# Will this change to a Trainium2 kernel pass its check?

The kernel runs 3 model parts in a row (pythia, phi, minicpm) on the 8 cores of one Trainium2 chip. It is written with Tile and Bass and kept as a source tree under src/, which a build step joins into one file. The check builds it, runs it in the instruction-level simulator with the race detector on, and compares the outputs with a reference. The source before the change passes.

## The change

~~~diff
--- a/src/common/packer.py
+++ b/src/common/packer.py
@@ -1,5 +1,5 @@
 from random import Random
-SEED, ROUNDS, TRIES, MORE = 129, 12, 4000, 4000
+SEED, ROUNDS, TRIES, MORE = 104, 12, 4000, 4000
 class Bundle:
     def __init__(self, slots):
         self.slots, self.first, self.last = slots, slots[0].first, slots[0].last
--- a/src/phi/up.py
+++ b/src/phi/up.py
@@ -83,20 +83,19 @@
     up(8, 10)
     turn(4)
     normalize(env, 8, 12)
-    beside.end()
-def run_mid(env):
+def run_mid(env, beside):
     env.stream.run("phi_mid_down_loads", down_loads(env, range(UP_DOWNS, MID_DOWNS)))
     env.stream.start(residual_loads(env), env.pool)
     spread_rows(env)
     convert_angles(env)
     env.pool.tensor_copy(out=env.bupf[:], in_=env.bup[:])
     project_up(env, 10, 12)
+    beside.at(12)
     normalize(env, 12, 16)
     project_up(env, 12, UP_CUTS[NORM_CUT][0])
-def run_norm(env, last_rows):
+    beside.end()
+def run_norm(env):
     normalize(env, 16, 20)
-    for step in last_rows:
-        step()
     project_up(env, 14, 18)
     project_up(env, 18, 20, by_feature=True)
     save_up(env)
--- a/src/pythia/plan.py
+++ b/src/pythia/plan.py
@@ -4,7 +4,7 @@
     D, FQ, FREE_DOWNS, FU, HANDED_ON, HC, HD, KD, NF, NT, OT, OW, PARTS, QKV_CUTS, ROT, SPLIT, T, UP_CUTS,
 )
 HEAD, ATTENTION, UP, DOWN, LATE, LAST, TAIL = (
-    "pythia.head", "pythia.attention", "pythia.up", "pythia.down", "pythia.late", "pythia.last", "phi.norm",
+    "pythia.head", "pythia.attention", "pythia.up", "pythia.down", "pythia.late", "pythia.last", "phi.mid",
 )
 STORED = "phi.qk"
 def some(name, first, end, shape):
--- a/src/schedule.py
+++ b/src/schedule.py
@@ -68,12 +68,13 @@
     enter, exchange, stream = program.arena.enter, program.exchange, program.stream
     enter("phi.up")
     stores, sums, rows = pythia_down.tail(one, two.x)
-    phi_up.run(two, Beside({0: [stores]}))
+    beside = Beside({0: [stores], 12: [sums, rows]})
+    phi_up.run(two, beside)
     enter("phi.mid")
-    phi_up.run_mid(two)
+    phi_up.run_mid(two, beside)
     enter("phi.norm")
     stream.run("phi_down_loads", phi_loads.down_loads(two, range(MID_DOWNS, JT)) + phi_loads.out_loads(two))
-    phi_up.run_norm(two, [sums, rows])
+    phi_up.run_norm(two)
     enter("phi.qk")
     exchange.settle_last()
     buffers = phi_exchanges.buffers(two) + minicpm_exchanges.buffers(three)
~~~

## Review

The diff moves the steps named sums and rows from run_norm in src/phi/up.py to turn 12 of a Beside object inside run_mid, and changes the TAIL phase to phi.mid. This look around the hunk asks in which order run calls turn and beside.at.

~~~text
$ cat -n src/phi/up.py | sed -n '1,80p'
1	from src.common.base import ALU
2	from src.common.evacuate import add, copy, gelu, multiply
3	from src.common.heads import angle_tables
4	from src.common.vectors import rows_to_all, sum_of_biases
5	from src.phi.attention import mask_constant
6	from src.phi.config import JT, KD, MID_DOWNS, NORM_CUT, P, TT, UP_CUTS, UP_DOWNS
7	from src.phi.loads import down_loads, residual_loads
8	from src.phi.norm import (
9	    constants, copy_gain_bias, normalize, rstd, scale_x, shift, spread_gain_bias, spread_stats, turn_x, xg,
10	)
11	UP_AT = [
12	    [(j // 3, j % 3 * (P + 2)) for j in range(JT - 1)] + [(5, 2 * P)],
13	    [(3 + j // 4, j % 4 * P) for j in range(JT - 2)] + [(5, 0), (5, P)],
14	]
15	def open_up(env):
16	    env.up_acc = [env.bank("up", [P, 512]) for _ in range(6)]
17	def project_up(env, k0, k1, by_feature=False):
18	    order = [(k, j) for k in range(k0, k1) for j in range(JT)]
19	    if by_feature:
20	        order.sort(key=lambda kj: kj[1])
21	    for k, j in order:
22	        w, at = env.cut("wup", UP_CUTS, k)
23	        w = w[:, at, :].rearrange("p (m j) -> p j m", j=JT)
24	        for tt in range(TT):
25	            bank, at = UP_AT[tt][j]
26	            n = P + 2 - 2 * tt
27	            first = k == 0 and (tt, j) in ((0, 0), (0, 3), (0, 6), (1, 0), (1, 4), (1, 8))
28	            env.pe.matmul(
29	                env.up_acc[bank][:, at : at + n], w[:, j, :], xg(env, k, k + 1)[:, 0, tt, 0:n], start=first, stop=k == KD - 1,
30	                skip_group_check=True,
31	            )
32	def save_up(env):
33	    z, acc = env.saved, env.up_acc
34	    for kind, i in ((0, 0), (1, 0), (0, 1), (1, 1), (0, 2)):
35	        if kind:
36	            out, src = z[:, 4 * i : 4 * i + 4, 1, 0:P], acc[3 + i][:].rearrange("p (j t) -> p j t", j=4)
37	        else:
38	            out, src = z[:, 3 * i : 3 * i + 3, 0, :], acc[i][:, 0 : 3 * (P + 2)].rearrange("p (j t) -> p j t", j=3)
39	        copy(env.act, out, src)
40	    copy(env.act, z[:, 8:, 1, 0:P], acc[5][:, 0 : 2 * P].rearrange("p (j t) -> p j t", j=2))
41	    copy(env.act, z[:, 9, 0, :], acc[5][:, 2 * P : 3 * P + 2])
42	def finish_up(env, j0, j1):
43	    z, n = env.saved, j1 - j0
44	    multiply(env.dve, z[:, j0:j1, :, 0:P], z[:, j0:j1, :, 0:P], rstd(env).unsqueeze(1).to_broadcast([P, n, TT, P]))
45	    add(env.dve, env.up_bias[:, j0:j1], z[:, j0:j1, 0, P + 1], env.bupf[:, j0:j1])
46	    for j in range(j0, j1):
47	        env.dve.scalar_tensor_tensor(
48	            out=z[:, j, :, 0:P], in0=shift(env), scalar=z[:, j, 0, P : P + 1], in1=z[:, j, :, 0:P],
49	            op0=ALU.mult, op1=ALU.add,
50	        )
51	        out = env.hid[:, j, :].rearrange("p (t c) -> p t c", t=TT)
52	        gelu(env, out, z[:, j, :, 0:P], env.up_bias[:, j : j + 1])
53	def spread_rows(env):
54	    rows_to_all(env, env.bqkv[:], env.biases[:, 0:3, :])
55	    rows_to_all(env, env.bout[:], env.biases[:, 3:5, :])
56	    sum_of_biases(env, env.bsum[:], env.bout[:, 0, :], env.bout[:, 1, :])
57	def convert_angles(env):
58	    angle_tables(env.pool, env.cos2, env.sin2, env.cos[:], env.sin[:])
59	def prepare(env):
60	    constants(env)
61	    mask_constant(env)
62	def ahead(env):
63	    turn_x(env, 0)
64	    spread_gain_bias(env)
65	    scale_x(env, 0)
66	def run(env, beside):
67	    def up(k0, k1, **by):
68	        project_up(env, k0, k1, **by)
69	        beside.at(k1)
70	    turn = lambda c: (turn_x(env, c), scale_x(env, c))
71	    beside.at(0)
72	    copy_gain_bias(env)
73	    open_up(env)
74	    up(0, 3)
75	    turn(1)
76	    up(3, 6)
77	    spread_stats(env)
78	    turn(2)
79	    normalize(env, 0, 4)
80	    up(6, 8)
~~~

run calls up, so beside.at follows each project_up with k1; run_mid as in the diff would call at(12) after project_up(10, 12). The schedule hunk passes stores, sums and rows from pythia_down.tail. This look, from the schedule hunk, asks what encloses it: which phases precede and follow, and what Beside, settle_last and enter stand next to.

~~~text
$ cat -n src/schedule.py | sed -n '1,80p'
1	from contextlib import ExitStack
2	from src.common import consts
3	from src.common.exchange import Block
4	from src.common.handover import hand_over
5	from src.common.program import Program
6	from src.common.stream import ROW
7	from src.common.weave import Beside
8	from src.minicpm import attention as minicpm_attention
9	from src.minicpm import exchanges as minicpm_exchanges
10	from src.minicpm import ffn as minicpm_ffn
11	from src.minicpm import keys as minicpm_keys
12	from src.minicpm import loads as minicpm_loads
13	from src.minicpm import mix as minicpm_mix
14	from src.minicpm import plan as minicpm_plan
15	from src.minicpm import queries as minicpm_queries
16	from src.phi import down as phi_down
17	from src.phi import exchanges as phi_exchanges
18	from src.phi import loads as phi_loads
19	from src.phi import plan as phi_plan
20	from src.phi import qkv as phi_qkv
21	from src.phi import up as phi_up
22	from src.phi.config import JT, MID_DOWNS, UP_DOWNS
23	from src.phi.norm import finish_stats, norm_stats
24	from src.pythia import attention as pythia_attention
25	from src.pythia import down as pythia_down
26	from src.pythia import head as pythia_head
27	from src.pythia import plan as pythia_plan
28	from src.pythia import sums as pythia_sums
29	from src.pythia import up as pythia_up
30	PLANS = {"common": consts.PLAN, "pythia": pythia_plan.PLAN, "phi": phi_plan.PLAN, "minicpm": minicpm_plan.PLAN}
31	def run(tc, ins, outs):
32	    with ExitStack() as stack:
33	        program = Program(stack, tc, PLANS)
34	        stack.enter_context(tc.manual_schedule())
35	        one, two, three = (program.layer(name, ins, out) for name, out in zip(("pythia", "phi", "minicpm"), outs))
36	        run_pythia(program, one, two)
37	        run_phi(program, one, two, three)
38	        run_minicpm(program, one, two, three)
39	        program.exchange.close()
40	        program.arena.finish()
41	def run_pythia(program, one, two):
42	    enter, exchange, stream = program.arena.enter, program.exchange, program.stream
43	    enter("pythia.head")
44	    pythia_head.run(one)
45	    enter("pythia.attention")
46	    pythia_attention.run(one)
47	    enter("pythia.up")
48	    pythia_up.run(one)
49	    stream.run("phi_first_loads", phi_loads.first_loads(two))
50	    enter("pythia.down")
51	    pythia_down.prepare(one)
52	    program.consts.prepare_late()
53	    phi_up.prepare(two)
54	    stream.run("phi_early_loads", phi_loads.early_loads(two))
55	    exchange.open(pythia_sums.block(one, two.x))
56	    beside = Beside({3: [lambda: norm_stats(two, 0)], 5: [lambda: norm_stats(two, 1), lambda: finish_stats(two)]})
57	    pythia_down.begin(one)
58	    arrived = pythia_down.section(one, 0, two.x, beside)
59	    enter("pythia.late")
60	    stream.run("phi_second_loads", phi_loads.second_loads(two), arrived)
61	    pythia_down.section(one, 1, two.x, beside)
62	    beside.end()
63	    pythia_down.last_tile(one)
64	    enter("pythia.last")
65	    stream.run("phi_third_loads", phi_loads.qkv_loads(two) + phi_loads.down_loads(two, range(UP_DOWNS)))
66	    pythia_down.last_tile_rest(one, lambda: phi_up.ahead(two))
67	def run_phi(program, one, two, three):
68	    enter, exchange, stream = program.arena.enter, program.exchange, program.stream
69	    enter("phi.up")
70	    stores, sums, rows = pythia_down.tail(one, two.x)
71	    phi_up.run(two, Beside({0: [stores]}))
72	    enter("phi.mid")
73	    phi_up.run_mid(two)
74	    enter("phi.norm")
75	    stream.run("phi_down_loads", phi_loads.down_loads(two, range(MID_DOWNS, JT)) + phi_loads.out_loads(two))
76	    phi_up.run_norm(two, [sums, rows])
77	    enter("phi.qk")
78	    exchange.settle_last()
79	    buffers = phi_exchanges.buffers(two) + minicpm_exchanges.buffers(three)
80	    exchange.open(Block(phi_exchanges.NAMES + minicpm_exchanges.NAMES, buffers, sent=0))
~~~

The schedule puts stores at turn 0 in phi.up and opens phi.mid and phi.norm before settle_last at line 78; Beside is imported at line 7 from src.common.weave. This look follows that import and asks whether at runs turn 12 if it follows turn 0, and what end asserts.

~~~text
$ cat -n src/common/weave.py | sed -n '1,40p'
1	class Woven:
2	    def __init__(self, steps=()):
3	        self.todo = list(steps)
4	    def add(self, steps):
5	        self.todo += steps
6	    def run(self, n=None):
7	        now, self.todo = self.todo[:n], self.todo[len(self.todo) if n is None else n :]
8	        for step in now:
9	            step()
10	class Beside:
11	    def __init__(self, steps):
12	        self.steps = dict(steps)
13	    def at(self, mark):
14	        for step in self.steps.pop(mark, ()):
15	            step()
16	    def end(self):
17	        assert not self.steps, f"no such marks: {sorted(self.steps)}"
~~~

The schedule takes stores, sums and rows from pythia_down.tail at line 70. This look asks where tail, TAIL, the phase names and the users of last rows are set across src, so that the bodies of sums and rows can be opened.

~~~text
$ grep -rnE 'def tail|TAIL|"phi\.(up|mid|norm|qk)"|settle_last|last_rows|LAST\b|STORED' src
src/pythia/down.py:98:def tail(env, x):
src/pythia/plan.py:6:HEAD, ATTENTION, UP, DOWN, LATE, LAST, TAIL = (
src/pythia/plan.py:7:    "pythia.head", "pythia.attention", "pythia.up", "pythia.down", "pythia.late", "pythia.last", "phi.norm",
src/pythia/plan.py:9:STORED = "phi.qk"
src/pythia/plan.py:16:    hold(UP, LAST, **some("wdn", FREE_DOWNS, NF, [P, D])),
src/pythia/plan.py:37:    hold(UP, LAST, **some("hid", FREE_DOWNS, NF, [P, T])),
src/pythia/plan.py:39:    hold(DOWN, LAST, **some("recv", HANDED_ON, NT - 1, [P, N_CORES, OT])),
src/pythia/plan.py:40:    hold(DOWN, TAIL, late=True, **some("recv", NT - 1, NT, [P, N_CORES, OT])),
src/pythia/plan.py:41:    hold(DOWN, STORED, late=True, **each("part", [[P, N_CORES, n, OW] for n in PARTS])),
src/pythia/plan.py:42:    hold(DOWN, STORED, late=True, **each("mine", [[P, OT]] * NT)),
src/pythia/plan.py:45:    hold(DOWN, TAIL, F32, late=True, xres=[P, NT, OT], two=[P, 2, OT]),
src/schedule.py:69:    enter("phi.up")
src/schedule.py:72:    enter("phi.mid")
src/schedule.py:74:    enter("phi.norm")
src/schedule.py:77:    enter("phi.qk")
src/schedule.py:78:    exchange.settle_last()
src/common/base.py:15:    "phi.up", "phi.mid", "phi.norm", "phi.qk", "phi.v", "phi.down", "phi.last",
src/common/arena.py:5:CAREFUL = "phi.up"
src/common/consts.py:4:FIRST, LAST = STAGES[0], STAGES[-1]
src/common/consts.py:6:    hold(FIRST, LAST, ident=[P, P], zeros=[P, 512]),
src/common/consts.py:7:    hold(FIRST, LAST, F32, identf=[P, P]),
src/common/exchange.py:61:    def settle_last(self):
src/phi/plan.py:7:FIRST, EARLY, LATE, BEFORE, UP, MID, NORM, QK, V, DOWN, LAST = (
src/phi/plan.py:9:    "phi.up", "phi.mid", "phi.norm", "phi.qk", "phi.v", "phi.down", "phi.last",
src/phi/plan.py:11:TAIL, TRAVEL, SCORES, SUMMED, STORED = (
src/phi/plan.py:20:        stream(stage, LAST, **some(f"{name}_a", first, end, [P, FIRST_PART * CW])),
src/phi/plan.py:62:    hold(QK, LAST, recvh=[HEAD, N_CORES, NL]),
src/phi/plan.py:65:    hold(LAST, SUMMED, select0=[P, 32], select1=[P, 32]),
src/phi/plan.py:70:    hold(LAST, SUMMED, partial1=[P, D]),
src/phi/plan.py:73:    hold(LAST, TRAVEL, late=True, head=[HEAD, NL]),
src/phi/plan.py:74:    hold(LAST, LAST, F32, two=[HEAD, 2, NL]),
src/phi/plan.py:76:    hold(SUMMED, STORED, late=True, mine1=[P, TW]),
src/phi/plan.py:85:    banks(LAST, LAST, sums1=(0, 6, 1)),
src/phi/up.py:96:def run_norm(env, last_rows):
src/phi/up.py:98:    for step in last_rows:
src/minicpm/mix.py:53:def run(env, last_sums, last_rows, behind_mix, behind_x2):
src/minicpm/mix.py:68:    last_rows(two_banks(env, "rows_before"))
src/minicpm/config.py:34:    TAIL=(3, 1), BEFORE_FETCH=(5, 8), MIX=(2, 10), X2=(0, 20), ACTIVATION=(2, 4), SHARES_LEAVE=(1, 8), SHARES=(1, 6),
src/minicpm/plan.py:8:    "phi.qk", "phi.v", "phi.down", "phi.last",
src/minicpm/attention.py:120:    warm_bank(env, *WARM["TAIL"])
~~~

weave.py lines 13-17 show at pops a mark in any order and end asserts that none is left. The grep places tail at src/pythia/down.py line 98 and TAIL at plan.py lines 40 and 45, on recv, xres and two. This look at tail asks what sums and rows are.

~~~text
$ cat -n src/pythia/down.py | sed -n '50,118p'
50	SECTIONS = (4, 6)
51	def begin(env):
52	    env.chunks, env.sent = Chunks(env), 0
53	def section(env, n, x, beside):
54	    arrived = None
55	    env.chunks.run(SECTIONS[n])
56	    if n == 0:
57	        sums.residuals(env)
58	    for n in range(env.sent, SECTIONS[n]):
59	        i = SENDS[n][0]
60	        sums.send(env, n)
61	        if SENDS[n + 1][0] != i:
62	            sums.settle(env)
63	        beside.at(n + 1)
64	        if n + 1 in SUMS:
65	            done = SUMS[n + 1]
66	            sums.add_group(env, done)
67	            if done < HANDED_ON:
68	                arrived = sums.hand_on(env, done, x)
69	    env.sent = n + 1
70	    return arrived
71	def last_tile(env):
72	    i, env.last = NT - 1, [env.bank("last", [P, N_CORES, OW]) for _ in range(NCH)]
73	    for j in range(2):
74	        for c in range(NCH):
75	            mix_product(env, env.last[c][:], i, j, c)
76	    for f in range(FREE_DOWNS - 1):
77	        for c in range(NCH):
78	            hidden_product(env, env.last[c][:], i, f, c)
79	    def fill():
80	        rest_products(env, {c: env.last[c][:] for c in range(NCH)}, i)
81	        return [hidden_product(env, env.last[c][:], i, f, c) for c in range(NCH)][-1]
82	    f = FREE_DOWNS - 1
83	    env.pipeline.alone(fill, [*env.last, env.mixR, env.wo[2], env.hid[f], env.wdn[f]], "pythia_last")
84	def last_tile_rest(env, ahead):
85	    i = NT - 1
86	    for f in range(FREE_DOWNS, NF - 2):
87	        for c in range(NCH):
88	            hidden_product(env, env.last[c][:], i, f, c)
89	    ahead()
90	    for n, (tile, c0, c1) in enumerate(SENDS):
91	        if tile == i:
92	            out = sums.part(env, n)
93	            for c in range(c0, c1):
94	                for f in (NF - 2, NF - 1):
95	                    hidden_product(env, env.last[c][:], i, f, c)
96	                copy(env.dve if c % 2 else env.act, out[:, :, c - c0, :], env.last[c][:])
97	            sums.send(env, n)
98	def tail(env, x):
99	    sums.to_root(env, HANDED_ON)
100	    return [
101	        lambda: sums.store_handed_on(env, x),
102	        lambda: sums.add_group(env, NT - 1),
103	        lambda: sums.to_root(env, NT - 1),
104	    ]
~~~

down.py lines 99-104 make sums the lambda add_group(env, NT - 1) and rows the lambda to_root(env, NT - 1), both from the module sums that schedule.py line 28 imports from src.pythia as pythia_sums. This look asks on which engines both run, which tiles they use, and which wait stands in front of the received rows.

~~~text
$ cat -n src/pythia/sums.py | sed -n '1,70p'
1	from src.common.exchange import Block, scatter_columns
2	from src.common.handover import Rows, hand_over
3	from src.common.partials import sum_cores
4	from src.common.stream import ROW
5	from src.common.vectors import add_to_residual, sum_of_biases
6	from src.pythia.config import HANDED_ON, NT, OW, P, PARTS, SENDS
7	def groups(env):
8	    env.rows = {i: Rows(env, f"rows{i}", i * P, P) for i in range(HANDED_ON, NT)}
9	    return [env.numbered("recv", i) for i in range(NT)]
10	def block(env, x):
11	    names = [*(f"sum{i}" for i in range(NT)), *(f"out{i}" for i in range(NT))]
12	    rows = [env.rows[i].dram[:, :] for i in env.rows]
13	    return Block(names, [*(t[:] for t in (*env.groups, x)), *rows], sent=NT, alternate=True)
14	def part(env, n):
15	    if n not in env.parts:
16	        env.parts[n] = env.fresh(f"part{n % len(PARTS)}")
17	    return env.parts[n][:, :, 0 : SENDS[n][2] - SENDS[n][1], :]
18	def residuals(env):
19	    sum_of_biases(env, env.bsum[:], env.b16[:, 0], env.b16[:, 1])
20	    for i in range(NT):
21	        add_to_residual(env, env.xres[:, i], env.x16[:, i], env.bsum[:])
22	def send(env, n):
23	    i, c0, c1 = SENDS[n]
24	    here = env.groups[i][:, :, c0 * OW : c1 * OW]
25	    scatter_columns(env.exchange, f"sum{i}", here, part(env, n).rearrange("p s c n -> p s (c n)"), arrive=False)
26	    if SENDS[n] is SENDS[-1] or SENDS[n + 1][0] != i:
27	        env.exchange.arrive(f"sum{i}", env.groups[i][:])
28	def add_group(env, i):
29	    sum_cores(env.dve, env.numbered("mine", i)[:], env.groups[i][:], env.xres[:, i], env.two, env.exchange.arrivals_only)
30	def hand_on(env, i, x):
31	    return hand_over(env, f"out{i}", x[:, i, :], env.numbered("mine", i)[:].unsqueeze(1))
32	def settle(env):
33	    env.exchange.settle()
34	    env.exchange.next_sent()
35	def to_root(env, i):
36	    rows, mine = env.rows[i], env.numbered("mine", i)[:]
37	    env.exchange.to_root([rows.route(env, f"out{i}", [mine], rows.by_column(0, mine.shape[1]))])
38	def store_handed_on(env, x):
39	    for i in range(HANDED_ON):
40	        env.exchange.store(env.sp, env.rank(env.sp), env.out[i * P : (i + 1) * P, :], x[:, i, :], row=ROW)
~~~

sums.py lines 28-37 put add_group on env.dve with recv, mine, xres and two, handing exchange.arrivals_only to sum_cores, and to_root on the exchange; line 13 builds the block with sent=NT and alternate=True. Open hazards: memory of recv, xres and two after phi.mid, arrival and sent counts, DVE order. This look asks which semaphores the exchange increments and waits on.

~~~text
$ cat -n src/common/exchange.py | sed -n '1,80p'
1	from contextlib import ExitStack
2	from concourse import bass
3	from src.common.base import ENG, GROUPS, N_CORES
4	from src.common.order import no_wait, wait_for
5	from src.common.routes import seats
6	class Block:
7	    def __init__(self, names, buffers, sent=1, alternate=False):
8	        self.names, self.buffers, self.sent, self.alternate = list(names), list(buffers), sent, alternate
9	class Exchange:
10	    def __init__(self, tc):
11	        self.tc, self.nc, self.stack, self.cc, self.waiting = tc, tc.nc, ExitStack(), None, ()
12	    def open(self, block):
13	        self.close()
14	        names = block.names
15	        self.cc = self.stack.enter_context(self.tc.collective(
16	            replica_groups=GROUPS, shared_outs=block.buffers, sems=len(names) + block.sent,
17	            alternate_barrier_sems=block.alternate,
18	        ))
19	        sems = list(self.cc.sems)
20	        self.sents = sems[len(names) :]
21	        self.slots = dict(zip(names, sems))
22	        self.coming, self.rooted = dict.fromkeys(names, 0), dict.fromkeys(names, 0)
23	        self.triggers, self.waiting = [], set(names)
24	        self.forget_sent()
25	    def close(self):
26	        assert not self.waiting, f"nobody waits for {sorted(self.waiting)}"
27	        self.stack.close()
28	        self.cc = None
29	    def forget_sent(self):
30	        self.sources, self.broadcasts, self.pieces = [], 0, 0
31	    @property
32	    def sent(self):
33	        return self.sents[0] if self.sents else None
34	    def settle(self, seat=None, blocking=False):
35	        assert seat or not self.pieces
36	        count = self.broadcasts * self.nc.gpsimd.remote_dma_broadcast_local_sem_inc
37	        count += self.pieces * seat.engines(seat.rank, 0) if seat and seat.rank else 0
38	        self.cc.wait_inc(self.sent, count, acquire_for_writing=self.sources, block_collective=blocking)
39	    def next_sent(self):
40	        self.sents.pop(0)
41	        self.forget_sent()
42	    def broadcast(self, name, parts, sizes=None, after=None, **word):
43	        for dst, mine in parts:
44	            self.coming[name] += self.cc.remote_dma_broadcast_einops(
45	                dst, mine, remote_sem=self.slots[name], local_sem=self.sent, sizes=sizes, **word
46	            )
47	            if after is not None:
48	                wait_for(self.tc, self.cc.last_trigger.ins, after, "less urgent")
49	            self.triggers.append(self.cc.last_trigger)
50	            self.sources.append(mine)
51	            self.broadcasts += 1
52	    def mark(self):
53	        return self.nc.gpsimd.nop()
54	    def send(self, name, seat, target, pairs):
55	        to, mask = seat.chip[target], seat.mask(seat.rank, target)
56	        for dst, mine in pairs:
57	            self.cc.remote_dma(
58	                dst, mine, remote_sem=self.slots[name], local_sem=self.sent, pid=to.pnc, routing_id=to.rid,
59	                dma_engine_mask=mask,
60	            )
61	    def settle_last(self):
62	        for seat in seats(self.tc, ENG.Pool):
63	            self.settle(seat, blocking=True)
64	    def to_root(self, routes):
65	        for name, pieces, _ in routes:
66	            self.rooted[name] += len(pieces(0))
67	            self.pieces += len(pieces(0))
68	            self.sources += [mine for _, mine in pieces(0)]
69	            self.waiting.remove(name)
70	        for seat in seats(self.tc, ENG.Pool):
71	            for name, pieces, buffer in routes:
72	                if seat.rank:
73	                    self.send(name, seat, 0, pieces(seat.rank))
74	                else:
75	                    engines = sum(seat.engines(r, 0) for r in range(1, N_CORES))
76	                    self.cc.wait_inc(self.slots[name], self.rooted[name] * engines, acquire=[buffer])
77	    def to_root_fused(self, name, pieces, buffer, inc):
78	        self.waiting.remove(name)
79	        for seat in seats(self.tc, ENG.Pool):
80	            to = seat.chip[0]
~~~

exchange.py line 21 gives each name its own semaphore, line 69 removes a name once, and lines 70-76 issue the sends or the root's wait_inc per seat of Pool; settle_last at lines 61-63 counts pieces also on Pool. These lines did not show arrivals_only. This look, on in that file, asks what arrivals_only waits for and how arrive counts.

~~~text
$ cat -n src/common/exchange.py | sed -n '80,135p'
80	            to = seat.chip[0]
81	            there = lambda dst: bass.Dst(dst, rid=to.rid, pnc=to.pnc, write_sem=self.slots[name].sem)
82	            self.cc.remote_dma_fused([
83	                bass.RemoteDMATransfer(dma_engine_mask=mask, srcs=[bass.Src(mine)], dsts=[there(dst)])
84	                for dst, mine, mask in pieces(seat.rank)
85	            ])
86	            if seat.rank == 0:
87	                self.cc.wait_inc(self.slots[name], inc, acquire=[buffer])
88	    def swap(self, name, pieces, buffer):
89	        self.waiting.remove(name)
90	        for seat in seats(self.tc, ENG.Pool):
91	            mate = seat.rank ^ 1
92	            self.send(name, seat, mate, pieces(seat.rank))
93	            self.cc.wait_inc(self.slots[name], seat.engines(mate, seat.rank), acquire=[buffer])
94	    def arrive(self, name, *buffers):
95	        self.waiting.remove(name)
96	        return self.cc.wait_inc(self.slots[name], self.coming.pop(name), acquire=list(buffers))
97	    def arrivals_only(self, reader):
98	        return no_wait(self.tc, reader, self.triggers, "the arrivals cover the data")
99	    def store(self, queue, rank, out, src, row=None):
100	        queue.dma_start(out=out, in_=src, cond=rank == 0, max_dma_last_dim=row)
101	def scatter_columns(exchange, name, recv, mine, arrive=True):
102	    exchange.broadcast(name, [(recv, mine)], rearrange="R p S n -> S p R n")
103	    return exchange.arrive(name, recv) if arrive else None
104	def scatter_rows(exchange, name, recv, mine, each, after=None):
105	    exchange.broadcast(name, [(recv, mine)], after=after, rearrange="R (S i) f -> S (R i) f", sizes={"i": each})
106	    return exchange.arrive(name, recv)
107	def gather_rows(exchange, name, recv, mine):
108	    exchange.broadcast(name, [(recv, mine)], repeat="R p f -> S (R p) f")
109	    return exchange.arrive(name, recv)
110	def gather_columns(exchange, name, recv, mine, runs):
111	    by_core = recv.rearrange("p (c r f) -> p c r f", c=runs, r=N_CORES)
112	    exchange.broadcast(name, [(by_core, mine)], repeat="R p c f -> S p c R f")
113	    return exchange.arrive(name, recv)
~~~

exchange.py lines 94-98 put the arrival wait in arrive, which sums.send calls at line 27, and arrivals_only only passes the DVE reader to no_wait over the triggers. So the memory of recv, xres and two after phi.mid weighs. The grep named CAREFUL in src/common/arena.py; this look asks how tiles are placed by stage.

~~~text
$ cat -n src/common/arena.py | sed -n '1,75p'
1	from math import prod
2	from src.common.base import BF16, F32, P, STAGES
3	from src.common.packer import pack
4	SBUF_BYTES = 212832
5	CAREFUL = "phi.up"
6	ALIGN = 32
7	N_BANKS = 8
8	BANK = 2048
9	SIZE = {BF16: 2}
10	class Stay:
11	    def __init__(self, name, first, last):
12	        self.name, self.first, self.last = name, STAGES.index(first), STAGES.index(last)
13	    def meets(self, other):
14	        return self.first <= other.last and other.first <= self.last
15	    def check(self, name, stage):
16	        assert self.first <= stage <= self.last, f"{name} has no place in {STAGES[stage]}"
17	class Slot(Stay):
18	    def __init__(self, name, shape, dtype, first, last, bufs, late, loaded):
19	        super().__init__(name, first, last)
20	        self.shape, self.dtype, self.bufs, self.late, self.loaded = shape, dtype, bufs, late, loaded
21	        self.offset, self.made, self.tile = 0, 0, None
22	    @property
23	    def step(self):
24	        return -(-prod(self.shape[1:]) * SIZE.get(self.dtype, 4) // ALIGN) * ALIGN
25	    @property
26	    def size(self):
27	        return self.step * self.bufs
28	    @property
29	    def end(self):
30	        return self.offset + self.size
31	class Banks(Stay):
32	    def __init__(self, name, first, last, numbers):
33	        super().__init__(name, first, last)
34	        self.numbers, self.taken = numbers if isinstance(numbers, tuple) else (numbers,), 0
35	        assert all(0 <= n < N_BANKS for n in self.numbers), name
36	    def next(self):
37	        self.taken += 1
38	        return self.numbers[(self.taken - 1) % len(self.numbers)]
39	    def of(self, i):
40	        self.taken += 1
41	        return self.numbers[i]
42	def hold(first, last, /, dtype=BF16, bufs=1, late=False, loaded=False, **shapes):
43	    return [Slot(name, shape, dtype, first, last, bufs, late, loaded) for name, shape in shapes.items()]
44	def stream(first, last, /, **shapes):
45	    return hold(first, last, loaded=True, **shapes)
46	def banks(first, last, /, **numbers):
47	    return [Banks(name, first, last, n) for name, n in numbers.items()]
48	def each(name, shapes):
49	    return {f"{name}{i}": shape for i, shape in enumerate(shapes)}
50	def by_cut(name, cuts, shape):
51	    return each(name, (shape(k1 - k0) for k0, k1 in cuts))
52	def find_cut(cuts, k):
53	    return next((i, k - k0) for i, (k0, k1) in enumerate(cuts) if k0 <= k < k1)
54	class Arena:
55	    def __init__(self, stack, tc, plans):
56	        stays = [(f"{layer}.{s.name}", s) for layer, plan in plans.items() for part in plan for s in part]
57	        self.slots = {name: s for name, s in stays if isinstance(s, Slot)}
58	        self.banks = {name: s for name, s in stays if isinstance(s, Banks)}
59	        assert len(self.slots) + len(self.banks) == len(stays), "a plan has a name twice"
60	        beyond, _ = pack(self.slots.values(), SBUF_BYTES, STAGES.index(CAREFUL))
61	        assert not beyond, f"{beyond} bytes have no place: {self.usage()}"
62	        self.sbuf = stack.enter_context(tc.sbuf_pool(name="arena", bufs=1))
63	        self.psum = stack.enter_context(tc.psum_pool(name="banks", bufs=1))
64	        self.stage = 0
65	    def enter(self, stage):
66	        assert STAGES.index(stage) >= self.stage, f"{stage} is over"
67	        self.stage = STAGES.index(stage)
68	    def make(self, name):
69	        s = self.slots[name]
70	        s.check(name, self.stage)
71	        offset = s.offset + s.made % s.bufs * s.step
72	        s.made += 1
73	        return self.sbuf.tile(s.shape, s.dtype, name=name.replace(".", "_"), offset=offset)
74	    def tile(self, name):
75	        s = self.slots.get(name)
~~~

arena.py line 60 packs by stage with a CAREFUL stage, line 71 starts from the packed offset, and line 73 hands the tile to the sbuf pool. These lines did not show what late frees. Since a new seed may move offsets, this grep over src, from no_wait in exchange.py, asks where waits are removed and where late, loaded and careful act.

~~~text
$ grep -rnE 'no_wait\(|wait_for\(|\.late\b|\.loaded\b|careful|CAREFUL|remove_dep|def sum_cores|def (run|start|load)\(self|release|NORM, ' src
src/pythia/down.py:38:    def run(self, sends):
src/pythia/plan.py:7:    "pythia.head", "pythia.attention", "pythia.up", "pythia.down", "pythia.late", "pythia.last", "phi.norm",
src/schedule.py:59:    enter("pythia.late")
src/common/partials.py:5:def sum_cores(engine, out, recv, start, two, reader=lambda inst: inst, four=None):
src/common/packer.py:7:        self.late, self.loaded = slots[0].late, slots[0].loaded
src/common/packer.py:14:        groups.setdefault((s.first, s.last, s.late, s.loaded) if s.size <= small else s, []).append(s)
src/common/packer.py:23:def _cost(a, b, careful):
src/common/packer.py:26:    if min(first.last, second.first) < careful - 1 or gap > 2:
src/common/packer.py:28:    return (0, 8, 4)[gap] if first.late else (0, 3, 1)[gap] if second.loaded else int(gap == 1)
src/common/packer.py:31:    def __init__(self, parts, room, careful):
src/common/packer.py:35:        near = [[(j, _cost(parts[i], parts[j], careful)) for j in n if not meets(parts[i], parts[j])] for i in n]
src/common/packer.py:99:def pack(slots, room, careful):
src/common/packer.py:101:    layout = Layout(parts, room, careful)
src/common/base.py:14:    "pythia.head", "pythia.attention", "pythia.up", "pythia.down", "pythia.late", "pythia.last",
src/common/arena.py:5:CAREFUL = "phi.up"
src/common/arena.py:20:        self.shape, self.dtype, self.bufs, self.late, self.loaded = shape, dtype, bufs, late, loaded
src/common/arena.py:60:        beyond, _ = pack(self.slots.values(), SBUF_BYTES, STAGES.index(CAREFUL))
src/common/stream.py:6:    def start(self, queue, most=None):
src/common/stream.py:21:    def run(self, name, loads, after=None, row=ROW):
src/common/stream.py:25:                wait_for(self.tc, self.tc.active_crit_inst, after, "stream gate")
src/common/stream.py:38:            wait_for(self.tc, self.tc.active_crit_inst, after, "stream gate")
src/common/stream.py:40:    def start(self, loads, queue=None):
src/common/order.py:2:def wait_for(tc, inst, after, reason):
src/common/order.py:5:def no_wait(tc, inst, others, reason):
src/common/weave.py:6:    def run(self, n=None):
src/common/exchange.py:48:                wait_for(self.tc, self.cc.last_trigger.ins, after, "less urgent")
src/common/exchange.py:98:        return no_wait(self.tc, reader, self.triggers, "the arrivals cover the data")
src/common/pipeline.py:13:    def run(self, steps, banks, engines, finished, name):
src/phi/plan.py:7:FIRST, EARLY, LATE, BEFORE, UP, MID, NORM, QK, V, DOWN, LAST = (
src/phi/plan.py:8:    "pythia.up", "pythia.down", "pythia.late", "pythia.last",
src/phi/plan.py:30:    stream(EARLY, NORM, **w_up(NORM_CUT, len(UP_CUTS))),
src/phi/plan.py:33:    hold(EARLY, NORM, late=True, cos=[P, TT, ROT], sin=[P, TT, ROT], bup=[P, JT]),
src/phi/plan.py:35:    hold(LATE, NORM, xg0=[P, KC, TT, P + 2]),
src/phi/plan.py:36:    hold(LATE, NORM, F32, gbf=[P, KD, 2]),
src/phi/plan.py:40:    hold(BEFORE, NORM, late=True, biases=[1, len(ROWS), NL]),
src/phi/plan.py:41:    hold(UP, NORM, late=True, bout=[P, 2, NL]),
src/phi/plan.py:42:    hold(UP, NORM, xg1=[P, KD - KC, TT, P + 2]),
src/phi/plan.py:43:    hold(UP, NORM, F32, scaled=[P, KC, T]),
src/phi/plan.py:44:    hold(UP, NORM, F32, 2, shifts=[P, KC, T]),
src/phi/plan.py:50:    hold(NORM, V, F32, saved=[P, JT, TT, P + 2]),
(42 lines in all)
~~~

The grep shows packer.py using late and loaded in groups and cost (lines 14 and 28), waits cut only through no_wait as printed, and wait_for in stream.py lines 25 and 38 for a gate. None of the printed lines contains release. This look, from schedule line 75, asks whether a load in phi.norm keeps its own tile waits.

~~~text
$ cat -n src/common/stream.py | sed -n '1,55p'
1	from src.common.order import wait_for
2	ROW = 2560
3	class Load:
4	    def __init__(self, tiles, pieces, row=None):
5	        self.tiles, self.pieces, self.row = tiles, pieces, row
6	    def start(self, queue, most=None):
7	        return [queue.dma_start(out=out, in_=in_, max_dma_last_dim=self.row or most) for out, in_ in self.pieces]
8	def load(tile, source, part=None, row=None):
9	    return Load([tile], [(tile[:] if part is None else part, source)], row)
10	def cut_loads(env, name, cuts, pieces, only=None, rows=None):
11	    numbers = range(len(cuts)) if only is None else only
12	    tiles = [(i, env.numbered(name, i)) for i in numbers]
13	    return [Load([tile], pieces(tile, *cuts[i]), rows and rows[i]) for i, tile in tiles]
14	def k_major(ap, **sizes):
15	    return ap[:, :].rearrange("(p k) f -> p k f", **sizes)
16	class Stream:
17	    RING = 10
18	    def __init__(self, tc):
19	        self.tc, self.queue = tc, tc.nc.sync
20	        self.sems = [tc.alloc_semaphore(f"weights{i}") for i in range(self.RING)]
21	    def run(self, name, loads, after=None, row=ROW):
22	        done, counts = {}, [0] * len(self.sems)
23	        with self.tc.tile_critical(name=name, done=done):
24	            if after is not None:
25	                wait_for(self.tc, self.tc.active_crit_inst, after, "stream gate")
26	            for item in loads:
27	                sem, n = self.sems.pop(0), counts.pop(0)
28	                if n:
29	                    self.queue.wait_ge(sem, n)
30	                for piece in item.start(self.queue, row):
31	                    piece.then_inc(sem, 16)
32	                    n += 16
33	                done[(sem, n)] = item.tiles
34	                self.sems.append(sem)
35	                counts.append(n)
36	    def wait(self, after):
37	        with self.tc.tile_critical(name="stream_gate", done={}):
38	            wait_for(self.tc, self.tc.active_crit_inst, after, "stream gate")
39	            self.queue.nop()
40	    def start(self, loads, queue=None):
41	        for item in loads:
42	            item.start(queue or self.queue)
~~~

stream.py lines 23-35 hold the loads in one tile_critical with ring semaphores, and no wait is removed there. The earlier grep lists phi/plan.py lines with NORM. This look asks which tiles begin in NORM, and so may take the bytes of recv, xres and two once these end in phi.mid.

~~~text
$ cat -n src/phi/plan.py | sed -n '7,66p'
7	FIRST, EARLY, LATE, BEFORE, UP, MID, NORM, QK, V, DOWN, LAST = (
8	    "pythia.up", "pythia.down", "pythia.late", "pythia.last",
9	    "phi.up", "phi.mid", "phi.norm", "phi.qk", "phi.v", "phi.down", "phi.last",
10	)
11	TAIL, TRAVEL, SCORES, SUMMED, STORED = (
12	    "minicpm.queries", "minicpm.travel", "minicpm.scores", "minicpm.mix", "minicpm.ffn",
13	)
14	def w_up(n0, n1):
15	    return dict(list(by_cut("wup", UP_CUTS, lambda n: [P, n, FL]).items())[n0:n1])
16	def some(name, first, end, shape):
17	    return {f"{name}{i}": shape for i in range(first, end)}
18	def both_parts(stage, name, first, end):
19	    return [
20	        stream(stage, LAST, **some(f"{name}_a", first, end, [P, FIRST_PART * CW])),
21	        stream(stage, TRAVEL, **some(f"{name}_b", first, end, [P, D - FIRST_PART * CW])),
22	    ]
23	BEHIND_BANKS = (3, 5)
24	PLAN = [
25	    stream(FIRST, UP, **w_up(0, FIRST_CUTS)),
26	    hold(EARLY, BEFORE, gain_bias=[2 * KS, DC]),
27	    hold(EARLY, MID, late=True, x=[P, TT, D]),
28	    stream(EARLY, UP, **w_up(FIRST_CUTS, MID_CUT)),
29	    stream(EARLY, MID, **w_up(MID_CUT, NORM_CUT)),
30	    stream(EARLY, NORM, **w_up(NORM_CUT, len(UP_CUTS))),
31	    stream(EARLY, QK, **some("wqk", 0, EARLY_QKS, [P, 2, KC, NL])),
32	    stream(LATE, QK, **some("wqk", EARLY_QKS, KS, [P, 2, KC, NL])),
33	    hold(EARLY, NORM, late=True, cos=[P, TT, ROT], sin=[P, TT, ROT], bup=[P, JT]),
34	    hold(EARLY, UP, F32, stats=[P, TT, KS * 6], eps=[P, 1]),
35	    hold(LATE, NORM, xg0=[P, KC, TT, P + 2]),
36	    hold(LATE, NORM, F32, gbf=[P, KD, 2]),
37	    hold(EARLY, V, F32, mask=[P, P]),
38	    hold(LATE, UP, F32, mv=[P, TT, 2], s32=[P, 2, TT]),
39	    hold(LATE, UP, parts0=[P, 2, TT], parts1=[P, 2, TT]),
40	    hold(BEFORE, NORM, late=True, biases=[1, len(ROWS), NL]),
41	    hold(UP, NORM, late=True, bout=[P, 2, NL]),
42	    hold(UP, NORM, xg1=[P, KD - KC, TT, P + 2]),
43	    hold(UP, NORM, F32, scaled=[P, KC, T]),
44	    hold(UP, NORM, F32, 2, shifts=[P, KC, T]),
45	    hold(UP, V, F32, cos2=[P, TT, 2, ROT], sin2=[P, TT, 2, ROT], spread=[P, 2, T], bupf=[P, JT]),
46	    hold(UP, V, bqkv=[P, 3, NL]),
47	    hold(UP, DOWN, xres=[P, TT, NL]),
48	    hold(UP, DOWN, F32, bsum=[P, NL]),
49	    stream(BEFORE, V, **each("wv", [[P, KC, NL]] * KS)),
50	    hold(NORM, V, F32, saved=[P, JT, TT, P + 2]),
51	    hold(UP, V, hT=[P, KD, T]),
52	    *both_parts(BEFORE, "wdown", 0, UP_DOWNS),
53	    *both_parts(MID, "wdown", UP_DOWNS, MID_DOWNS),
54	    *both_parts(NORM, "wdown", MID_DOWNS, JT),
55	    *both_parts(NORM, "wo", 0, 3),
56	    hold(QK, V, qk=[P, TT, 2 * HL, E], qkT=[E, 2 * HL, T]),
57	    hold(QK, V, F32, qk_full=[P, 2, NL], rot_a=[P, 2 * HL, 2 * ROT], rot_b=[P, 2 * HL, 2 * ROT]),
58	    hold(QK, V, F32, neg=[P, TT, HL], up_bias=[P, JT]),
59	    hold(QK, DOWN, F32, sums=[P, TT, HL]),
60	    hold(QK, DOWN, p0=[P, HL, P], p1=[P, HL, T], v=[P, TT, NL]),
61	    hold(QK, TRAVEL, hid=[P, JT, T]),
62	    hold(QK, LAST, recvh=[HEAD, N_CORES, NL]),
63	    hold(QK, TRAVEL, recv0=[P, D]),
64	    hold(QK, SUMMED, recv1=[P, D]),
65	    hold(LAST, SUMMED, select0=[P, 32], select1=[P, 32]),
66	    hold(DOWN, DOWN, pT=[P, HL, 3 * P], mix=[P, TT, 3 * P], mixT0=[P, 3, P]),
~~~

phi/plan.py lines 50, 54 and 55 show saved, the wdown tiles from MID_DOWNS on and the wo tiles beginning in NORM, so they may take the bytes of recv, xres and two. The readers now run in phi.mid, before any of these. The fit under seed 104 and the library's release of reused bytes were not read and stay open. The check is to show whether the changed kernel passes.

## Verdict

1. The change runs sums (add_group on DVE) and rows (to_root on Pool) at mark 12 in run_mid, ends the last recv, xres and two at phi.mid instead of phi.norm, and packs with seed 104.
2. Marks: weave.py lines 13-17 pop 0 in run and 12 in run_mid; end then finds none left. Closed.
3. Lifetime: add_group (down.py line 102, sums.py lines 28-29) uses recv, xres and two while the stage is still phi.mid; to_root (down.py line 103, sums.py lines 35-37) uses mine. mine stays until phi.qk (plan.py line 42), where settle_last counts its sends. phi/plan.py lines 50, 54 and 55 begin saved, the wdown tiles from MID_DOWNS on and wo in phi.norm, after the readers in program order. The release of reused bytes in the library was not read; likely ordered.
4. Arrival: arrive (exchange.py line 96) stands in sums.send in pythia.last, before both positions. arrivals_only hands the triggers to no_wait. Closed in the source order.
5. Counts: each name has its own semaphore (line 21); pieces of both to_root calls still meet one settle_last on Pool, in the same mutual order. Closed.
6. Blocking: the root's wait_inc, which has no block_collective, moves earlier, and the other cores' sends read mine, which add_group writes. A cycle is unlikely.
7. Weighing most: packing. arena.py line 61 refuses leftovers; the shorter lifetime eases phi.norm, yet the fit under seed 104 stays open. It likely fits.

Forecast: passes.

## The check

~~~text
tile_stack_pythia_phi_minicpm.py: 50 modules, 2892 lines
Relative error of output 0 in the simulator: 4.097e-03
Relative error of output 1 in the simulator: 6.069e-03
Relative error of output 2 in the simulator: 7.815e-03
1 passed
~~~

## What the pass rests on

The check passed with errors of 4.097e-03, 6.069e-03 and 7.815e-03. Two candidates remain: the arrival wait of exchange.py line 96, and the readers in phi.mid standing before the tiles of phi.norm. This grep in the Tile library asks where a tile placed at a given offset waits for, or releases, an earlier tile on the same bytes.

~~~text
$ grep -rnE 'overlap|offset=|def wait_inc|acquire|def release|released|manual_schedule' lib/concourse/tile.py
(library or docs, not printed)
~~~

The grep pointed to lib/concourse/tile.py lines 727-801 for wait_inc and to 629-681 for the collective, and did not show how a placed tile releases bytes. The reading of wait_inc asks what exactly later accesses wait for when acquire names the buffer, and what the reader loses if it is not named.

~~~text
$ cat -n lib/concourse/tile.py | sed -n '727,805p'
(library or docs, not printed)
~~~

For buffers that the peers wrote and that acquire names, the docstring of wait_inc in tile.py has this core's later reads and writes wait for the arrivals; so losing recv there would likely lose the order of its reader. arrivals_only goes to no_wait, and the look at src/common/order.py asks whether no_wait itself checks or cuts an edge.

~~~text
$ cat -n src/common/order.py | sed -n '1,20p'
1	from concourse import mybir
2	def wait_for(tc, inst, after, reason):
3	    sync = mybir.DependencyInfo(mybir.DependencyClass.Sync, mybir.DependencyReason.DATA)
4	    tc.add_manual_dep(inst, after.ins.name, sync, reason=reason)
5	def no_wait(tc, inst, others, reason):
6	    for other in others:
7	        tc.declare_no_dep(inst.ins, other.ins, reason=reason)
8	    return inst
~~~

arrivals_only hands its reader to no_wait, and add_group in sums.py line 29 hands arrivals_only to sum_cores, which the grep placed at src/common/partials.py line 5. This look asks which instruction of sum_cores reads recv and which of them goes through the reader argument.

~~~text
$ cat -n src/common/partials.py | sed -n '1,30p'
1	from src.common.base import N_CORES
2	from src.common.evacuate import add
3	def chunk_of(w, c, chunks):
4	    return w.rearrange("p (s c n) -> p c s n", s=N_CORES, c=chunks)[:, c]
5	def sum_cores(engine, out, recv, start, two, reader=lambda inst: inst, four=None):
6	    a, b = recv[:, 0:4, :] if four is None else four, two[:, :, 0 : recv.shape[2]]
7	    reader(add(engine, a, recv[:, 0:4, :], recv[:, 4:8, :]))
8	    reader(add(engine, b, a[:, 0:2, :], a[:, 2:4, :]))
9	    if start is None:
10	        add(engine, out, b[:, 0, :], b[:, 1, :])
11	    else:
12	        add(engine, b[:, 0, :], b[:, 0, :], b[:, 1, :])
13	        add(engine, out, b[:, 0, :], start)
14	def add_up(env, acc, parts, reader=lambda matmul: matmul, start=False):
15	    for i, part in enumerate(parts):
16	        reader(env.pe.matmul(acc, env.ident[:], part, start=start and i == 0, stop=True, skip_group_check=True))
~~~

order.py lines 5-8 show that no_wait calls declare_no_dep for each trigger, and partials.py lines 6-8 show that the first two adds of sum_cores go through it; the first reads the received bytes and writes its sum over half of them. The acquire of the arrivals names recv. What does the check report if the wait for the last tile names another buffer?

The arrival wait of sums.send names recv of the last tile in acquire, so the adds of sum_cores on DVE, now at mark 12 in phi.mid and thus earlier, wait for the peers' broadcasts. arrivals_only has no_wait declare no dependency of the first two adds on the triggers. If the wait for the last tile names the part tile that was sent instead, the semaphore and its count stay as they are, but the adds likely lose their order after the peers' writes to recv. The race detector should then report a race on recv.

~~~diff
--- a/src/pythia/sums.py
+++ b/src/pythia/sums.py
@@ -24,7 +24,7 @@
     here = env.groups[i][:, :, c0 * OW : c1 * OW]
     scatter_columns(env.exchange, f"sum{i}", here, part(env, n).rearrange("p s c n -> p s (c n)"), arrive=False)
     if SENDS[n] is SENDS[-1] or SENDS[n + 1][0] != i:
-        env.exchange.arrive(f"sum{i}", env.groups[i][:])
+        env.exchange.arrive(f"sum{i}", env.groups[i][:] if i < NT - 1 else part(env, n))
 def add_group(env, i):
     sum_cores(env.dve, env.numbered("mine", i)[:], env.groups[i][:], env.xres[:, i], env.two, env.exchange.arrivals_only)
 def hand_on(env, i, x):
~~~

The build likely goes through and the run fails with a data race (RaceCondition) between a peer's remote write to pythia_recv of the last tile and the DVE add that reads it on the receiving core.

~~~text
tile_stack_pythia_phi_minicpm.py: 50 modules, 2892 lines
E   concourse.bass_interp.WorkerRaceCondition: Worker process crashed during simulation: 1 (exit code 1), 2 (exit code 1), 3 (exit code 1), 4 (exit code 1), 5 (exit code 1), 6 (exit code 1), 7 (exit code 1), 8 (exit code 1)
E   Worker 1 raised bass_rust.RaceCondition: Multi-core race on pythia_recv3_1737: prior op issued by core 1, current op issued by core 0 (detected on core 0)
E   READ(pythia_recv3_1737) without proper synchronization with prior op WRITE(pythia_recv3_1737) that updates collective_4_88 to 2, but this READ only waited on collective_4_88 >= 0.
E   Prior Instruction I-5625 :  PL RemoteDMABroadcastHostgenTriggerAnt wait:S[Activation_88]>=103 out=[dt.bfloat16@pythia_recv3_1737_set:[[2560, 128], [320, 8], [1, 192]]] in=[dt.bfloat16@pythia_part2_5615_set:[[1536, 128], [1, 1536]]] contiguous_bytes=384 remote_sem=117 remote_sem_name=collective_4_88 local_sem_update=SyncUpdate(sync_type='semaphore', id=113, ant_name='collective_0_88', update_mode='sem-add-imm', update_value=16, update_reg=None) src_stride_d=384 src_stride_i=262144 src_stride_j=0 dst_stride_s=640 dst_stride_i=262144 dst_stride_j=0 dim_i=128 dim_j=1 dst_shared=False cce=0 cce_dtype=0 replica_group_size=8 port_peer_only=False  layer=timed_kernel
E   Current Instruction I-6151 : DVE TensorTensor out=[dt.bfloat16@pythia_recv3_1737_set:[[2560, 128], [1, 1280]]] in=[dt.bfloat16@pythia_recv3_1737_set:[[2560, 128], [1, 1280]], dt.bfloat16@pythia_recv3_1737_set+1280:[[2560, 128], [1, 1280]]] op=AluOpType.add  update:S[DVE_88]++1 layer=timed_kernel
E   Prior WRITE AP: PhysicalAccessPattern(ap=[[2560, 128], [1, 192]], offset=320, dtype=dt.bfloat16, dynamic_ap_info=None, memref='pythia_recv3_1737', memsetref='pythia_recv3_1737_set', shape_register=None, bass_ap=None)
E   Current READ AP: PhysicalAccessPattern(ap=[[2560, 128], [1, 1280]], offset=0, dtype=dt.bfloat16, dynamic_ap_info=None, memref='pythia_recv3_1737', memsetref='pythia_recv3_1737_set', shape_register=None, bass_ap=None)
E   Shadow view of prior WRITE:1462
E   Shadow view of current READ:1807
E   Prior Instruction Traceback:
E     File "test_sim_stack_pythia_phi_minicpm.py", line 1161, in test_tile_stack_pythia_phi_minicpm
E       _rtest()
E     File "test_sim_stack_pythia_phi_minicpm.py", line 867, in test_tile_stack_pythia_phi_minicpm
E       _ret = tile_stack_pythia_phi_minicpm_kernel(tc, ins, outs)
E     File "src/main.py:9, in tile_stack_pythia_phi_minicpm_kernel
E       schedule__run(tc, ins, outs)
E     File "src/schedule.py:36, in schedule__run
E       schedule__run_pythia(program, one, two)
E     File "src/schedule.py:66, in schedule__run_pythia
E       pythia_down__last_tile_rest(one, lambda: phi_up__ahead(two))
E     File "src/pythia/down.py:97, in pythia_down__last_tile_rest
E       pythia_sums__send(env, n)
E     File "src/pythia/sums.py:25, in pythia_sums__send
E       common_exchange__scatter_columns(env.exchange, f"sum{i}", here, pythia_sums__part(env, n).rearrange("p s c n -> p s (c n)"), arrive=False)
E     File "src/common/exchange.py:102, in common_exchange__scatter_columns
E       exchange.broadcast(name, [(recv, mine)], rearrange="R p S n -> S p R n")
E     File "src/common/exchange.py:44, in broadcast
E       self.coming[name] += self.cc.remote_dma_broadcast_einops(
E     File "concourse/tile.py", line 989, in remote_dma_broadcast_einops
E     File "concourse/bass.py", line 830, in remote_dma_broadcast_einops
E   Current Instruction Traceback:
E     File "test_sim_stack_pythia_phi_minicpm.py", line 1161, in test_tile_stack_pythia_phi_minicpm
E       _rtest()
E     File "test_sim_stack_pythia_phi_minicpm.py", line 867, in test_tile_stack_pythia_phi_minicpm
E       _ret = tile_stack_pythia_phi_minicpm_kernel(tc, ins, outs)
E     File "src/main.py:9, in tile_stack_pythia_phi_minicpm_kernel
E       schedule__run(tc, ins, outs)
E     File "src/schedule.py:37, in schedule__run
...
E     File "src/common/evacuate.py:20, in common_evacuate__add
E       return engine.tensor_tensor(out=out, in0=a, in1=b, op=common_base__ALU.add)
E   caused by RuntimeError: in instruction I-6151: OpDebugInfo(OpDebugInfoData { op_name: None, tensorizer_id: None, filename: Some("tile_stack_pythia_phi_minicpm.py"), lineno: Some(318), bass_funcname: Some("common_evacuate__add"), kernel_name: Some("test_tile_stack_pythia_phi_minicpm:timed_kernel"), 
E   (The other workers' errors are in this exception's `raised`, and on stderr.)
1 failed
~~~

## Why

The change runs add_group for the last tile, recv3, on DVE at mark 12 in run_mid, while recv3, xres and two last through phi.mid in src/pythia/plan.py. sums.send calls arrive in src/common/exchange.py, whose wait_inc names recv3 in acquire; the first two adds of sum_cores pass through arrivals_only, which declares no dependency on the triggers. The changed kernel passed. With that acquire naming a part tile instead, the run failed with RaceCondition on pythia_recv3: the DVE read only waited on collective_4_88 >= 0, although the broadcast write updates it to 2. The two runs isolate that acquire; they do not isolate the earlier mark, the shorter lifetime or seed 104. In these runs, the add that reads recv3 held when the arrival wait named recv3 and raced when it named a part tile.

Read before the verdict: src/phi/up.py:1-80, src/schedule.py:1-80, src/common/weave.py:1-40, src/pythia/down.py:50-118, src/pythia/sums.py:1-70, src/common/exchange.py:1-80, src/common/exchange.py:80-135, src/common/arena.py:1-75, src/common/stream.py:1-55, src/phi/plan.py:7-66.
